# Will this change to a Trainium2 kernel pass its check?

The kernel runs 3 model parts in a row (gemma, jetmoe, whisper) on the 8 cores of one Trainium2 chip. It is written with Tile and Bass and kept as a source tree under src/, which a build step joins into one file. The check builds it, runs it in the instruction-level simulator with the race detector on, and compares the outputs with a reference. The source before the change passes.

## The change

~~~diff
--- a/src/common/exchange.py
+++ b/src/common/exchange.py
@@ -73,8 +73,9 @@
         every = [piece for parity in range(2) for _, pieces in moves(parity) for piece in pieces]
         self._sent(lane, EVERY_ENGINE, [src for _, src in every])
         self.announce((arrived, EVERY_ENGINE, [dst for dst, _ in every]))
-    def route(self, moves, engines, buffers):
-        arrived, lane = self.arrivals.pop(0), self._lane()
+    def route(self, moves, engines, buffers, lane=True):
+        arrived, lane = self.arrivals.pop(0), self._lane(lane)
+        how = {} if lane is None else {"local_sem": lane}
         for arm, rank in self.peers.arms():
             free, transfers = (1 << EVERY_ENGINE) - 1, []
             routes = [(*self.peers.reach(arm, receiver), receiver, pieces) for receiver, pieces in moves(rank)]
@@ -84,7 +85,7 @@
                 mine = sum(1 << e for e in mine)
                 free &= ~mine
                 transfers.append(self._transfer(to, mine, pieces, arrived))
-            self.cc.remote_dma_fused(transfers, local_sem=lane)
+            self.cc.remote_dma_fused(transfers, **how)
         (total,) = {sum(n for (r, _), n in engines.items() if r == rank) for rank in range(N_CORES)}
         assert {sum(n for (_, r), n in engines.items() if r == rank) for rank in range(N_CORES)} == {total}
         self._sent(lane, total, [src for rank in range(N_CORES) for _, pieces in moves(rank) for _, src in pieces])
--- a/src/jetmoe/ahead.py
+++ b/src/jetmoe/ahead.py
@@ -41,9 +41,10 @@
         k.last = turn(k.nc, [ps[:, a, :] for a in range(n)], blocks, k.const.ident)
         return lambda: copy(k.nc, "scalar", k.ahead_send[1][:].rearrange("p (n c) -> p n c", c=P), ps[:])
     return products
-def send_ahead(k, i):
+def send_ahead(k, i, lane):
     return k.ex.scatter(
-        k.ahead_recv[i][:], k.ahead_send[i][:], "R (u r) (S f) -> S (R r) u f", sizes=dict(u=UA), announce=False
+        k.ahead_recv[i][:], k.ahead_send[i][:], "R (u r) (S f) -> S (R r) u f", sizes=dict(u=UA), announce=False,
+        lane=lane,
     )
 def split_columns(rank):
     lo, hi, parts = rank * DSL, (rank + 1) * DSL, []
@@ -61,7 +62,7 @@
 def send_shared(k):
     def moves(rank):
         return [(to, [(k.s_ahead[:, there], k.s_send[:, 0, here])]) for to, there, here in split_columns(rank)]
-    return k.ex.route(moves, SPLIT_ENGINES, [k.s_ahead[:]])
+    return k.ex.route(moves, SPLIT_ENGINES, [k.s_ahead[:]], lane=False)
 def turned_pairs(k, m, tokens):
     ident = k.const.ident[0:tokens, 0:tokens]
     here = [(of[0:tokens, m:FIRST:2], ident) for of in (k.x_ahead, k.s_ahead)]
--- a/src/jetmoe/order.py
+++ b/src/jetmoe/order.py
@@ -112,8 +112,7 @@
     down_section(k, p)
 def send_first(k):
     k.tc.mark_branch_hint_location("overflow", "LikelyTaken")
-    k.ahead_sent = [send_ahead(k, 0)]
-    k.ex.settle()
+    k.ahead_sent = [send_ahead(k, 0, lane=False)]
 def fallback(k):
     with k.tc.If(k.overflows > 0, preferred_fallthrough_block=True, label="overflow"):
         recompute_dense(k)
@@ -127,7 +126,7 @@
     steps, rows = {}, {}
     def send_rest():
         background.settle()
-        k.ahead_sent.append(send_ahead(k, 1))
+        k.ahead_sent.append(send_ahead(k, 1, lane=True))
     def send(g):
         background.settle()
         rows[g] = send_rows(k, g)
~~~

## Review

The diff lets route and the scatter called in send_ahead run without a local semaphore lane, and drops k.ex.settle in send_first. The first question, from the hunk in src/common/exchange.py: what do _lane, _sent, scatter and announce do with a lane that is None or False?

~~~text
$ cat -n src/common/exchange.py | sed -n '1,80p'
1	import concourse.bass as bass
2	from concourse.kernels.custom_comms import collective
3	from src.common.base import ALL, ALU, N_CORES
4	from src.common.peers import Peers
5	RING = 51
6	EVERY_ENGINE = 16
7	class Net:
8	    def __init__(self, tc):
9	        self.tc, self.nc, self.peers, self.opened = tc, tc.nc, Peers(tc), 0
10	    def block(self, buffers, slots, stream):
11	        n = slots if self.opened else RING
12	        self.opened += 1
13	        return self.tc.collective(replica_groups=ALL, shared_outs=list(buffers), sems=n, stream=stream)
14	class Exchange:
15	    def __init__(self, net, buffers, sends, lanes, stream=None, tally=False):
16	        self.tc, self.nc, self.peers = net.tc, net.nc, net.peers
17	        self.block = net.block(buffers, sends + lanes, stream)
18	        self.cc = self.block.__enter__()
19	        slots = list(self.cc.sems)[-(sends + lanes) :]
20	        self.arrivals, self.lanes, self.tally = slots[:sends], slots[sends:], tally
21	        self.unread = []
22	        self.to_root = []
23	        self.at_root = []
24	    def _lane(self, wanted=True):
25	        if not wanted:
26	            return None
27	        lane = self.lanes.pop(0)
28	        self.lanes.append(lane)
29	        while not self.tally and any(u[0] is lane for u in self.unread):
30	            self._settle_oldest()
31	        return lane
32	    def _close(self):
33	        if self.block is not None:
34	            self.block.__exit__(None, None, None)
35	            self.block = None
36	    def _sent(self, lane, count, sources):
37	        self._close()
38	        if lane is not None:
39	            self.unread.append((lane, count, sources))
40	    @property
41	    def last_send(self):
42	        return self.cc.last_trigger
43	    def everyone(self, dst, src, announce=True, lane=True, **pattern):
44	        arrived, lane = self.arrivals.pop(0), self._lane(lane)
45	        how = {} if lane is None else {"local_sem": lane}
46	        inc = self.cc.remote_dma_broadcast_einops(dst, src, remote_sem=arrived, **how, **pattern)
47	        self._sent(lane, self.nc.gpsimd.remote_dma_broadcast_local_sem_inc, [src])
48	        if announce:
49	            self.announce((arrived, inc, [dst]))
50	        return arrived, inc, [dst]
51	    def scatter(self, dst, src, pattern, **how):
52	        return self.everyone(dst, src, rearrange=pattern, **how)
53	    def gather(self, dst, src):
54	        free = " ".join("abcd"[: len(src.shape) - 1])
55	        return self.everyone(dst, src, repeat=f"R p {free} -> S p R {free}")
56	    def announce(self, arrival):
57	        sem, inc, buffers = arrival
58	        self.cc.wait_inc(sem, inc, acquire=buffers)
59	    def _transfer(self, to, mask, pieces, arrived):
60	        pieces = [([src], [bass.Dst(dst, rid=to.rid, pnc=to.pnc, write_sem=arrived.sem)]) for dst, src in pieces]
61	        return bass.RemoteDMATransfer(dma_engine_mask=mask, pieces=pieces, alu_op=bass.HOSTGEN_ALU_COPY)
62	    def pair(self, moves):
63	        arrived, lane = self.arrivals.pop(0), self._lane()
64	        share = EVERY_ENGINE // len(moves(0))
65	        for arm, rank in self.peers.arms():
66	            transfers = []
67	            for n, (flip, pieces) in enumerate(moves(rank % 2)):
68	                to, mask = self.peers.reach(arm, rank ^ flip)
69	                mine = sum(1 << e for e in range(n * share, (n + 1) * share))
70	                assert mask & mine == mine, (arm.logical, mask)
71	                transfers.append(self._transfer(to, mine, pieces, arrived))
72	            self.cc.remote_dma_fused(transfers, local_sem=lane)
73	        every = [piece for parity in range(2) for _, pieces in moves(parity) for piece in pieces]
74	        self._sent(lane, EVERY_ENGINE, [src for _, src in every])
75	        self.announce((arrived, EVERY_ENGINE, [dst for dst, _ in every]))
76	    def route(self, moves, engines, buffers):
77	        arrived, lane = self.arrivals.pop(0), self._lane()
78	        for arm, rank in self.peers.arms():
79	            free, transfers = (1 << EVERY_ENGINE) - 1, []
80	            routes = [(*self.peers.reach(arm, receiver), receiver, pieces) for receiver, pieces in moves(rank)]
~~~

With lane None nothing enters self.unread, so no later settle tracks the source's read for that send. Route's lane=False does likewise. From those lines, what do the rest of route, settle and _settle_oldest do, and what source access does the settle wait on?

~~~text
$ cat -n src/common/exchange.py | sed -n '80,140p'
80	            routes = [(*self.peers.reach(arm, receiver), receiver, pieces) for receiver, pieces in moves(rank)]
81	            for to, mask, receiver, pieces in sorted(routes, key=lambda r: r[1].bit_count()):
82	                mine = [e for e in range(EVERY_ENGINE) if mask & free & 1 << e][: engines[rank, receiver]]
83	                assert len(mine) == engines[rank, receiver], (arm.logical, receiver)
84	                mine = sum(1 << e for e in mine)
85	                free &= ~mine
86	                transfers.append(self._transfer(to, mine, pieces, arrived))
87	            self.cc.remote_dma_fused(transfers, local_sem=lane)
88	        (total,) = {sum(n for (r, _), n in engines.items() if r == rank) for rank in range(N_CORES)}
89	        assert {sum(n for (_, r), n in engines.items() if r == rank) for rank in range(N_CORES)} == {total}
90	        self._sent(lane, total, [src for rank in range(N_CORES) for _, pieces in moves(rank) for _, src in pieces])
91	        return arrived, total, buffers
92	    def root(self, pieces, buffers, lane=True, own=False, wait=True):
93	        arrived, lane = self.arrivals.pop(0), self._lane(lane)
94	        if lane is not None:
95	            self.to_root.append((lane, [src for _, src in pieces(0)]))
96	        for arm, rank in self.peers.arms():
97	            to, mask = self.peers.reach(arm, 0)
98	            if rank or own:
99	                how = {} if lane is None else {"local_sem": lane}
100	                self.cc.remote_dma_fused([self._transfer(to, mask, pieces(rank), arrived)], **how)
101	            if not rank and wait:
102	                self._wait_at_root(arrived, own, mask, buffers)
103	        self._close()
104	        if not wait:
105	            self.at_root.append((arrived, own))
106	    def _wait_at_root(self, arrived, own, mask, buffers):
107	        increments = self.peers.root_increments + own * mask.bit_count()
108	        self.cc.wait_inc(arrived, increments, acquire=list(buffers))
109	    def root_arrived(self, buffers):
110	        for arm, rank in self.peers.arms():
111	            mask = self.peers.reach(arm, 0)[1]
112	            sent = [s for s, (_, own) in zip(self.to_root, self.at_root) if rank or own]
113	            for lane in {id(lane): lane for lane, _ in sent}.values():
114	                sources = [sources for other, sources in sent if other is lane]
115	                count = len(sources) * mask.bit_count()
116	                self.cc.wait_inc(lane, count, acquire_for_writing=sum(sources, []), block_collective=True)
117	            for arrived, own in () if rank else self.at_root:
118	                self._wait_at_root(arrived, own, mask, buffers)
119	        self.at_root, self.to_root = [], []
120	    def _settle_oldest(self):
121	        lane, count, sources = self.unread.pop(0)
122	        self.cc.wait_inc(lane, count, acquire_for_writing=sources, block_collective=True)
123	    def release(self, tile):
124	        while any(src.tensor.name == tile[:].tensor.name for u in self.unread for src in u[2]):
125	            self._settle_oldest()
126	    def settle(self):
127	        if self.tally and self.unread:
128	            sources = [src for u in self.unread for src in u[2]]
129	            self.unread = [(self.unread[0][0], sum(u[1] for u in self.unread), sources)]
130	        while self.unread:
131	            self._settle_oldest()
132	def sum_over_cores(tc, part, total):
133	    collective(tc, "AllReduce", ALU.add, ALL, ins=[part], outs=[total])
134	def gather_over_cores(tc, part, every):
135	    collective(tc, "AllGather", ALU.bypass, ALL, ins=[part], outs=[every])
~~~

The settle waits acquire each unread source for writing; a send without a lane leaves no entry in unread. From the diff's names: where are ahead_send, s_send, ahead_sent and the lanes of k.ex declared, written and sent in src, and who calls settle and send_shared?

~~~text
$ grep -rnE 'ahead_send|s_send\b|ahead_sent|s_sent|settle\(|release\(|send_first|send_shared|send_rest|Exchange\(|k\.ex\b *=|k\.last\b' src
src/jetmoe/down.py:60:        dst = k.ahead_send[0][:, first * P : (first + n) * P]
src/jetmoe/down.py:73:    done[p.ahead, len(AHEAD_BANKS)] = [k.ahead_send[0], *(k.ps[b] for b, _ in AHEAD_BANKS)]
src/jetmoe/fallback.py:139:        dve.tensor_tensor(columns, columns, k.s_send[:, b, :], ALU.add)
src/jetmoe/fallback.py:162:    for nothing in (k.s_ahead, k.s_send, k.weigh, k.weigh_ahead):
src/jetmoe/shared.py:58:        take = copy(nc, "scalar", k.s_send[:, b, :], shared_down_place(k))
src/jetmoe/shared.py:66:    return k.ex.scatter(sx, k.s_send[:, 1:TB, :], "R (S i) b f -> S (i b) R f", announce=False)
src/jetmoe/order.py:9:    collect_ahead, fill_table, make_spread, send_ahead, send_shared, sum_ahead, turn_rest,
src/jetmoe/order.py:84:    k.ex = Exchange(k.net, remote, sends=2 + 2 + len(k.ahead_recv) + N_GROUPS + len(more), lanes=4)
src/jetmoe/order.py:111:    k.ex.announce(send_shared(k))
src/jetmoe/order.py:113:def send_first(k):
src/jetmoe/order.py:115:    k.ahead_sent = [send_ahead(k, 0)]
src/jetmoe/order.py:116:    k.ex.settle()
src/jetmoe/order.py:123:    k.ex.announce(k.ahead_sent[0])
src/jetmoe/order.py:125:    k.ex_root = Exchange(k.net, [k.y[:]], sends=N_GROUPS * (TB - 1) + 1, lanes=1, stream="root")
src/jetmoe/order.py:128:    def send_rest():
src/jetmoe/order.py:129:        background.settle()
src/jetmoe/order.py:130:        k.ahead_sent.append(send_ahead(k, 1))
src/jetmoe/order.py:132:        background.settle()
src/jetmoe/order.py:134:    def send_shared_rows():
src/jetmoe/order.py:142:        k.ex.announce(k.ahead_sent[1])
src/jetmoe/order.py:148:    steps.update(send_rest=send_rest, send_shared=send_shared_rows, add_ahead=add_ahead, done=k.ex.settle)
src/jetmoe/plan.py:27:    lay("keep", hs=(2, [P, FSL]), s_send=[P, TB, DSL], sx=[P, D])
src/jetmoe/plan.py:34:    k.ahead_send = [k.tile("rows", "ahead0", [AHEAD, NEXT_D], at=at)]
src/jetmoe/plan.py:35:    k.ahead_send += [k.tile("rows", "ahead1", [AHEAD, D - NEXT_D], at=at + 2 * NEXT_D)]
src/jetmoe/routed.py:83:        (p.sent, TB): [k.s_send, k.hs_all, k.wsd],
src/jetmoe/ahead.py:41:        k.last = turn(k.nc, [ps[:, a, :] for a in range(n)], blocks, k.const.ident)
src/jetmoe/ahead.py:42:        return lambda: copy(k.nc, "scalar", k.ahead_send[1][:].rearrange("p (n c) -> p n c", c=P), ps[:])
src/jetmoe/ahead.py:46:        k.ahead_recv[i][:], k.ahead_send[i][:], "R (u r) (S f) -> S (R r) u f", sizes=dict(u=UA), announce=False
src/jetmoe/ahead.py:61:def send_shared(k):
src/jetmoe/ahead.py:63:        return [(to, [(k.s_ahead[:, there], k.s_send[:, 0, here])]) for to, there, here in split_columns(rank)]
src/jetmoe/ahead.py:76:            k.last = accumulate(k.nc, ps[:], pairs)
src/jetmoe/combine.py:11:            k.last = turn(k.nc, [ps[:, a, :] for a in range(n)], blocks, k.const.ident)
src/jetmoe/combine.py:28:            k.last = accumulate(k.nc, ps[:], pairs)
src/whisper/cross_kv.py:26:            k.last = turn(nc, [pt[:, a, :] for a in range(5)], blocks, k.const.ident)
src/whisper/cross_kv.py:36:            k.last = accumulate(nc, cell["ps"][:], pairs, start=half == 0, stop=half == 1)
src/whisper/cross_kv.py:65:            k.last = accumulate(nc, cell["ps"][:], pairs, start=half == 0, stop=half == 1)
src/whisper/order.py:46:    k.ex = Exchange(k.net, [tile[:] for tile in k.remote], sends=19, lanes=1, stream="whisper", tally=True)
src/whisper/order.py:96:    others["send_shared"]()
src/whisper/order.py:103:    k.background.settle()
src/whisper/order.py:111:    k.background.settle()
(62 lines in all)
~~~

The grep showed ahead_send[0] written in src/jetmoe/down.py near line 60 and handed to done at 73; s_send is written in src/jetmoe/shared.py line 58 and listed with p.sent at routed.py line 83. From order.py 84 to 148: in what order do send_shared and the section steps run?

~~~text
$ cat -n src/jetmoe/order.py | sed -n '76,155p'
76	    for b in (2, 3):
77	        sum_squares(k, b)
78	    for h in range(2):
79	        transpose_half(k, 3, h, "vector")
80	    norm_scales(k, 1)
81	def connect(k, more):
82	    remote = [k.hs_all, k.s_ahead, *k.ahead_recv, *k.y_recv]
83	    remote = [k.sx[0:OWN, :], *(tile[:] for tile in remote), *more]
84	    k.ex = Exchange(k.net, remote, sends=2 + 2 + len(k.ahead_recv) + N_GROUPS + len(more), lanes=4)
85	def before_routed(k):
86	    shared_products(k, 0)
87	    hs = [shared_activate(k, 0)]
88	    shared_products(k, 1)
89	    slot_scales_prepare(k)
90	    slot_scales(k)
91	    hs.append(shared_activate(k, 1))
92	    evacuate_gathered(k, (ND - 1,))
93	    shared_products(k, 2)
94	    shared_turn(k, 0, hs[0])
95	    evacuate_gathered(k, range(0, 4))
96	    shared_turn(k, 1, hs[1])
97	    hs.append(shared_activate(k, 2))
98	    evacuate_gathered(k, range(4, BLOCKS_BEFORE))
99	    shared_products(k, 3)
100	    shared_turn(k, 2, hs[2])
101	def routed(k):
102	    p = k.pipe
103	    keep_own_rows(k)
104	    gate_section(k, p)
105	    sent = shared_gather_send(k)
106	    load_window_starts(k)
107	    up_start_section(k, p)
108	    for arrival in sent:
109	        k.ex.announce(arrival)
110	    up_section(k, p)
111	    k.ex.announce(send_shared(k))
112	    down_section(k, p)
113	def send_first(k):
114	    k.tc.mark_branch_hint_location("overflow", "LikelyTaken")
115	    k.ahead_sent = [send_ahead(k, 0)]
116	    k.ex.settle()
117	def fallback(k):
118	    with k.tc.If(k.overflows > 0, preferred_fallthrough_block=True, label="overflow"):
119	        recompute_dense(k)
120	def handed(k, m, tokens):
121	    return turned_pairs(k, m, tokens)
122	def announce_ahead(k):
123	    k.ex.announce(k.ahead_sent[0])
124	def open_root(k):
125	    k.ex_root = Exchange(k.net, [k.y[:]], sends=N_GROUPS * (TB - 1) + 1, lanes=1, stream="root")
126	def others(k, background, bank):
127	    steps, rows = {}, {}
128	    def send_rest():
129	        background.settle()
130	        k.ahead_sent.append(send_ahead(k, 1))
131	    def send(g):
132	        background.settle()
133	        rows[g] = send_rows(k, g)
134	    def send_shared_rows():
135	        rows["shared"] = shared_rows_exchange(k)
136	    def add(g):
137	        if g == 0:
138	            k.ex.announce(rows["shared"])
139	        k.ex.announce(rows[g])
140	        background.play(sum_rows(k, g, bank))
141	    def add_ahead():
142	        k.ex.announce(k.ahead_sent[1])
143	        background.play(sum_ahead(k, bank))
144	    for g in range(N_GROUPS):
145	        steps[f"turn{g}"] = lambda g=g: background.play(turn_rows(k, g, bank))
146	        steps[f"send{g}"], steps[f"add{g}"] = (lambda g=g: send(g)), (lambda g=g: add(g))
147	    steps["turn_rest"] = lambda: background.play([turn_rest(k, bank)])
148	    steps.update(send_rest=send_rest, send_shared=send_shared_rows, add_ahead=add_ahead, done=k.ex.settle)
149	    return dict(steps, open_root=lambda: open_root(k))
150	def collections(k):
151	    parts = [lambda g=g, b=b: collect(k, g, b) for g in range(N_GROUPS) for b in range(1, TB)]
152	    return [lambda: collect_ahead(k), *parts]
153	def collected(k):
154	    k.ex_root.root_arrived([k.y[:]])
155	    look_back(k.nc, [k.y])
~~~

The same grep result pointed to src/jetmoe/down.py lines 60 and 73 as the places where ahead_send[0] is written and released. What does done hold for each key, and which tile is released at which semaphore, in the lines around these two?

~~~text
$ cat -n src/jetmoe/down.py | sed -n '18,85p'
18	def down_order(n):
19	    _, rows, col, cols = DOWN[n]
20	    groups = [GROUPS[g] for g in range(N_GROUPS) if COMPLETE[g] == n]
21	    spans = [range(first - col, first - col + count) for first, count in groups] or [range(cols)]
22	    return [(a, c) for span in spans for a in range(rows) for c in span]
23	def down_pieces(k, p, pieces, between=()):
24	    between, count = dict(between), 0
25	    seen = 0
26	    for n in pieces:
27	        row, _, col, cols = DOWN[n]
28	        piece = k.ring.take(k.nc.tensor, 2 * N_PIECES + n)
29	        order = down_order(n)
30	        ends = {sum(GROUPS[g]) - 1: p.full[g] for g in range(N_GROUPS - 1) if COMPLETE[g] == n}
31	        for a, c in order:
32	            fb, blk = row + a, col + c
33	            need = max(down_place(blk)[0], fb // PER_BANK) + 1
34	            if n <= COMPLETE[0] and need > seen:
35	                k.nc.tensor.wait_ge(p.upped, need)
36	                seen = need
37	            between.pop(count, lambda: None)()
38	            count += 1
39	            mm = down_matmul(k, piece[:, ts(a * cols + c, P)], fb, blk)
40	            sems = [ends[blk]] if fb == NF - 1 and blk in ends else []
41	            done = [p.spent] if n >= SPENT_FROM else [p.spent, k.ring.freed]
42	            p.signal(mm, *(sems + done * ((a, c) == order[-1])))
43	def cut_ahead(k, p, g, name):
44	    nc, b = k.nc, CUT_BANKS[g][name]
45	    at, n = DOWN_BANKS[b]
46	    getattr(nc, name).wait_ge(*((p.spent, len(DOWN)) if g == N_GROUPS - 1 else (p.full[g], 1)))
47	    last = copy(nc, name, k.ahead_cut[:, at : at + n, :], bank_view(k.ps[b], n, width=AHEAD))
48	    if g < len(AHEAD_BANKS):
49	        last.then_inc(p.ahead_cut[g], 1)
50	def turn_ahead(k, p, g):
51	    nc, (first, n) = k.nc, GROUPS[g]
52	    nc.tensor.wait_ge(p.ahead_cut[g], len(CUT_BANKS[g]))
53	    rows = k.ps[AHEAD_BANKS[g][0]][0:AHEAD, :].bitcast(BF16)
54	    blocks = [k.ahead_cut[:, first + a, :] for a in range(n)]
55	    turn(nc, [rows[:, ts(a, P)] for a in range(n)], blocks, k.const.ident, raises=(p, [p.ahead_turned]))
56	def copy_ahead(k, p, g, name):
57	    nc, (first, n), (b, engine) = k.nc, GROUPS[g], AHEAD_BANKS[g]
58	    if name == engine:
59	        getattr(nc, name).wait_ge(p.ahead_turned, g + 1)
60	        dst = k.ahead_send[0][:, first * P : (first + n) * P]
61	        copy(nc, name, dst, k.ps[b][0:AHEAD, :].bitcast(BF16)[:, 0 : n * P]).then_inc(p.ahead, 1)
62	def cut_windows(k, p, g, name):
63	    nc, b = k.nc, CUT_BANKS[g][name]
64	    at, n = DOWN_BANKS[b]
65	    for c in range(N_CORES):
66	        src = bank_view(k.ps[b], n)[:, :, bass.ds(k.start_of[c], WIN)].rearrange("p a (u r) -> p a u r", u=2)
67	        dst = k.yw[:, at : at + n, :, c, :]
68	        last = copy(nc, name, dst, src)
69	    last.then_inc(p.cut[g], 1)
70	def cut_done(k, p):
71	    done = {(p.cut[g], len(CUT_BANKS[g])): [k.ps[b] for b in CUT_BANKS[g].values()] for g in range(N_GROUPS)}
72	    done[p.cut[N_GROUPS - 1], len(CUT_BANKS[N_GROUPS - 1])] += [k.yw, k.ahead_cut, k.hid, k.const.ident]
73	    done[p.ahead, len(AHEAD_BANKS)] = [k.ahead_send[0], *(k.ps[b] for b, _ in AHEAD_BANKS)]
74	    for n in range(SPENT_FROM, len(DOWN)):
75	        done[p.spent, n + 1] = k.ring.holding(2 * N_PIECES + n, 2 * N_PIECES + n)
76	    return done
77	def down_section(k, p):
78	    with k.sections.timed("down", cut_done(k, p)):
79	        down_pieces(k, p, range(0, COMPLETE[0] + 1))
80	        turns = {at: lambda g=g: turn_ahead(k, p, g) for g, at in enumerate(CUT_TIME)}
81	        down_pieces(k, p, range(COMPLETE[0] + 1, len(DOWN)), turns)
82	        for name in ("vector", "scalar"):
83	            for g in (0, 1):
84	                cut_ahead(k, p, g, name)
85	            for g in (0, 1):
~~~

order.py 111 announces send_shared's arrival before down_section, and down.py 73 lists ahead_send[0] with p.ahead in the section's done. cut_done's dict goes to k.sections.timed: where is that defined, and which lines of src call send_first, fallback and announce_ahead?

~~~text
$ grep -rnE 'def timed|send_first|fallback\(|announce_ahead|collect_ahead|others\(|before_routed\(|routed\(k|open_root|root_arrived|collected\(|send_rest|recompute_dense' src
src/jetmoe/fallback.py:141:def recompute_dense(k):
src/jetmoe/order.py:9:    collect_ahead, fill_table, make_spread, send_ahead, send_shared, sum_ahead, turn_rest,
src/jetmoe/order.py:18:from src.jetmoe.fallback import overflow_counts, overflow_flag, overflow_limits, recompute_dense
src/jetmoe/order.py:38:    load_routed(k, 0, after)
src/jetmoe/order.py:85:def before_routed(k):
src/jetmoe/order.py:101:def routed(k):
src/jetmoe/order.py:113:def send_first(k):
src/jetmoe/order.py:117:def fallback(k):
src/jetmoe/order.py:119:        recompute_dense(k)
src/jetmoe/order.py:122:def announce_ahead(k):
src/jetmoe/order.py:124:def open_root(k):
src/jetmoe/order.py:126:def others(k, background, bank):
src/jetmoe/order.py:128:    def send_rest():
src/jetmoe/order.py:148:    steps.update(send_rest=send_rest, send_shared=send_shared_rows, add_ahead=add_ahead, done=k.ex.settle)
src/jetmoe/order.py:149:    return dict(steps, open_root=lambda: open_root(k))
src/jetmoe/order.py:152:    return [lambda: collect_ahead(k), *parts]
src/jetmoe/order.py:153:def collected(k):
src/jetmoe/order.py:154:    k.ex_root.root_arrived([k.y[:]])
src/jetmoe/ahead.py:80:def collect_ahead(k):
src/jetmoe/loads.py:12:def load_routed(k, part, after=None):
src/whisper/order.py:95:    others["open_root"]()
src/whisper/order.py:118:    others["send_rest"]()
src/schedule.py:14:        jetmoe.before_routed(j)
src/schedule.py:21:        whisper.cross_output(w, stores=lambda: jetmoe.collected(j))
src/schedule.py:51:    w.others = jetmoe.others(j, w.background, w.next_bank)
src/schedule.py:52:    jetmoe.send_first(j)
src/schedule.py:53:    jetmoe.fallback(j)
src/schedule.py:55:    whisper.take_input(w, j.ex, partial(jetmoe.handed, j), lambda: jetmoe.announce_ahead(j))
src/common/sections.py:11:    def timed(self, name, done):
src/common/exchange.py:109:    def root_arrived(self, buffers):
~~~

The list showed send_first at schedule.py 52 directly before fallback at 53, and k.sections.timed at src/common/sections.py 11. The dropped settle may have been needed before fallback touches s_send (fallback.py 139 adds it to columns, 162 lists it in a loop). What does timed do with a section's done dict?

~~~text
$ cat -n src/common/sections.py | sed -n '1,60p'
1	class Sections:
2	    def __init__(self, tc):
3	        self.tc, self.held = tc, {}
4	    def listed(self, kind, n):
5	        held = self.held.setdefault(kind, [])
6	        while len(held) < n:
7	            held.append(self.tc.alloc_semaphore(f"{kind}{len(held)}"))
8	        return held[:n]
9	    def counted(self, name, kind, n):
10	        return Section(self.tc, name, self.listed(kind, n))
11	    def timed(self, name, done):
12	        return self.tc.tile_critical(name=name, done={at: [tile[:] for tile in tiles] for at, tiles in done.items()})
13	class Signals:
14	    def __init__(self):
15	        self.owed = []
16	    def signal(self, instruction, *sems):
17	        queue = [*self.owed, *sems]
18	        if queue:
19	            instruction.then_inc(queue[0], 1)
20	        self.owed = queue[1:]
21	class Section:
22	    def __init__(self, tc, name, sems):
23	        self.tc, self.name, self.sems, self.done = tc, name, sems, {}
24	        self.count = [0] * len(sems)
25	    def __enter__(self):
26	        self.guard = self.tc.tile_critical(name=self.name, done=self.done)
27	        self.marker = self.guard.__enter__()
28	        return self
29	    def __exit__(self, *error):
30	        return self.guard.__exit__(*error)
31	    def mark(self, instruction, n, tiles=(), by=1):
32	        instruction.then_inc(self.sems[n], by)
33	        self.count[n] += by
34	        at = self.sems[n], self.count[n]
35	        self.done.setdefault(at, []).extend(tile[:] for tile in tiles)
36	        return at
37	    def wait(self, engine, *marks):
38	        for sem, value in marks:
39	            engine.wait_ge(sem, value)
~~~

sections.py showed that timed passes the done dict to tile_critical, and that Signals gives an instruction at most one increment; the code of neither names a tile, though the dict built at down.py 73 holds ahead_send[0], the source of the first scatter. What does the library, and its documentation, make of a remote DMA without local_sem?

~~~text
$ grep -rnE 'local_sem( is|:| =|=)|without a? ?local_sem|acquire_for_writing' lib/concourse
(library or docs, not printed)
~~~

The grep pointed to lib/concourse/tile_rust.pyi lines 672 and 828 and open_sends.py line 2; the last says of descriptor-ring resets that Tile's waits at them cover its own completion semaphores alone, not a kernel semaphore given as local_sem. From tile_rust.pyi around 672: when may Tile not use its own completion semaphore?

~~~text
$ cat -n lib/concourse/tile_rust.pyi | sed -n '650,725p'
(library or docs, not printed)
~~~

Lines 671-674 say that, among other exceptions, a Sync add_manual_dep does not make from_inst wait for the finish of a to_name that is a send with local_sem; with open_sends.py line 2, a send without it likely gets Tile's own completion wait. The dropped settle also covered any earlier send that kept its lane. Which exchange sends stand in src, with which lanes and sources, and where is settle called?

~~~text
$ grep -rnE 'ex(_root)?\.(everyone|scatter|gather|pair|route|root|release|settle)\(|lane=|ex\.(release|settle)|def shared_gather_send|def send_rows|def shared_rows_exchange' src
src/jetmoe/shared.py:43:def shared_gather_send(k):
src/jetmoe/shared.py:47:        sent.append(k.ex.everyone(k.hs_all[:, js, :], src, announce=False, lane=False, **how))
src/jetmoe/shared.py:64:def shared_rows_exchange(k):
src/jetmoe/shared.py:66:    return k.ex.scatter(sx, k.s_send[:, 1:TB, :], "R (S i) b f -> S (i b) R f", announce=False)
src/jetmoe/order.py:116:    k.ex.settle()
src/jetmoe/order.py:148:    steps.update(send_rest=send_rest, send_shared=send_shared_rows, add_ahead=add_ahead, done=k.ex.settle)
src/jetmoe/ahead.py:45:    return k.ex.scatter(
src/jetmoe/ahead.py:64:    return k.ex.route(moves, SPLIT_ENGINES, [k.s_ahead[:]])
src/jetmoe/ahead.py:86:    k.ex_root.root(pieces, [k.y[:]], own=True, wait=False)
src/jetmoe/combine.py:16:def send_rows(k, g):
src/jetmoe/combine.py:18:    return k.ex.scatter(k.y_recv[g][:], k.y_send[g][:], pattern, announce=False)
src/jetmoe/combine.py:35:    k.ex_root.root(
src/whisper/cross_attn.py:89:    k.ex.gather(k.CO[:], k.cmixO[:])
src/whisper/cross_attn.py:90:    k.ex.gather(k.CM[:], k.cmixC[:])
src/whisper/cross_kv.py:93:    k.ex.pair(moves)
src/whisper/cross_kv.py:101:    k.ex.pair(moves)
src/whisper/mlp.py:103:    k.ex.scatter(k.Y3[:], parts, "R (S s) f -> S (R s) f", sizes=dict(s=16))
src/whisper/mlp.py:115:    k.ex.root(lambda rank: [(k.OUT[:, rank, :], k.yc[:])], [k.OUT[:]], lane=False)
src/whisper/order.py:177:    k.ex.settle()
src/whisper/self_attn.py:32:    k.ex.pair(moves)
src/whisper/self_attn.py:78:    k.ex.gather(k.MO[:], k.mixO[:])
src/whisper/self_attn.py:80:    k.ex.everyone(k.MC[:], k.mixC[:], repeat="R (s q) t -> S (R s) q t", sizes=dict(s=16, q=2))
src/whisper/cross_query.py:24:    k.ex.pair(moves)
src/gemma/order.py:115:    k.ex.settle()
src/gemma/order.py:157:            k.ex.settle()
src/gemma/attention.py:41:    k.ex.gather(k.mixT[t][:], k.mix[t][:])
src/gemma/qkv.py:36:    k.ex.pair(lambda parity: [(flip, [(slots[parity], mine)]) for flip in (1, 0)])
src/gemma/oproj.py:24:    k.ex.gather(k.h_main[t][:].rearrange("p (R j) q -> p R j q", j=2), a[:])
src/gemma/oproj.py:26:    k.ex.everyone(k.h_rest[t][:], b[:], repeat="R i j q -> S (R i) j q")
src/common/exchange.py:43:    def everyone(self, dst, src, announce=True, lane=True, **pattern):
src/common/exchange.py:92:    def root(self, pieces, buffers, lane=True, own=False, wait=True):
~~~

src/jetmoe/shared.py 47 already sends into parts of hs_all with lane=False, so the two changed sends are, of the k.ex sends up to send_first's settle, the ones whose lanes the old settle covered. The earlier hit at src/jetmoe/plan.py 27-35 lays s_send and ahead0: in which regions, and which other tiles are laid there?

~~~text
$ cat -n src/jetmoe/plan.py | sed -n '8,72p'
8	)
9	MINE2 = 16384
10	AHEAD_AT = 1920
11	KEEP_JUNK = 16384
12	RECV_AT = 18368
13	WEIGH_AT = 20832
14	def place_tiles(k):
15	    lay, groups = partial(k.space.lay, k), range(N_GROUPS)
16	    lay("xT", xT=[P, ND, T])
17	    lay("ws", ws=[P, 2, ND, FSL])
18	    k.free("xT", "ws")
19	    lay("x", F32, sg=[P, NF, CAP])
20	    k.free("x")
21	    lay("x", y=[P, TB, D])
22	    lay("xT", hid=[P, NF, CAP])
23	    k.y_send = [k.tile("ws", f"y_send{g}", [P, 2, group_width(g)]) for g in groups]
24	    lay("rows", hT=[P, ND, CAP], hsT=[P, 2, T], hs_last=[P, FSL])
25	    lay("keep", wsd=[P, FSJ, DSL])
26	    lay("keep", F32, sg_s=[P, FSL], sg_last=[P, FSL])
27	    lay("keep", hs=(2, [P, FSL]), s_send=[P, TB, DSL], sx=[P, D])
28	    k.junk = k.tile("keep", "junk", [P, D], at=KEEP_JUNK)
29	    lay("early", gates=[P, TB, E])
30	    k.ring = Ring(k.tc, [k.tile("ring", f"ring{i}", [P, PIECE]) for i in range(RING)])
31	    at = AHEAD_AT
32	    k.ahead_cut = k.tile("rows", "ahead_cut", [P, ND, AHEAD], at=at)
33	    at += 2 * ND * AHEAD
34	    k.ahead_send = [k.tile("rows", "ahead0", [AHEAD, NEXT_D], at=at)]
35	    k.ahead_send += [k.tile("rows", "ahead1", [AHEAD, D - NEXT_D], at=at + 2 * NEXT_D)]
36	    k.ahead_recv = [k.tile("keep", "ahead_recv0", [P, UA, FIRST], at=RECV_AT)]
37	    k.ahead_recv += [k.tile("keep", "ahead_recv1", [P, UA, REST], at=RECV_AT + 2 * UA * FIRST)]
38	    k.weigh_ahead = k.tile("keep", "weigh_ahead", [P, UA, P], at=WEIGH_AT)
39	    k.x_ahead = k.tile("keep", "x_ahead", [P, DSL], at=WEIGH_AT + 2 * UA * P)
40	    k.ahead_out = k.tile("keep", "ahead_out", [P, DSL], at=WEIGH_AT + 2 * UA * P + 2 * DSL)
41	    lay("hs_all", hs_all=[P, FSJ, T])
42	    k.yw = k.tile("hs_all", "yw", [P, ND, 2, N_CORES, 16], at=0)
43	    k.s_ahead = k.tile("keep", "s_ahead", [P, DSL], at=WEIGH_AT + 2 * UA * P + 4 * DSL)
44	    k.pair = k.tile("keep", "pair", [2 * OWN, OWN], at=WEIGH_AT + 2 * UA * P + 6 * DSL)
45	    k.y_recv = [k.tile("recv", f"y_recv{g}", [P, 2, group_width(g)]) for g in groups]
46	    k.mine = [
47	        k.tile(region, f"mine{g}", [OWN, group_width(g)], at=at)
48	        for g, (region, at) in enumerate((("mine0", 0), ("mine1", 0), ("x", MINE2)))
49	    ]
50	    k.ps = [k.bank(i, [P, 512]) for i in range(N_BANKS)]
51	    k.pipe = Pipeline(k)
52	def block_place(bank, slot):
53	    return bank[:, slot * STRIDE : slot * STRIDE + CAP]
54	def bank_view(bank, n, at=0, width=CAP):
55	    return bank[:, 0 : n * STRIDE].rearrange("p (a s) -> p a s", s=STRIDE)[:, :, at : at + width]
56	class Pipeline(Signals):
57	    def __init__(self, k):
58	        super().__init__()
59	        alloc = k.tc.alloc_semaphore
60	        for name in ("blocks", "gated", "upped", "filled", "taken", "ahead_turned"):
61	            setattr(self, name, alloc(name))
62	        self.full, self.ahead_cut = ([alloc(f"{n}{g}") for g in range(N_GROUPS - 1)] for n in ("full", "ahead_cut"))
63	        steps = k.sections.listed("step", 6 + N_GROUPS)
64	        self.started, self.tile3, self.summed, self.sent, self.spent, self.ahead, *self.cut = steps
~~~

plan.py gives rows to ahead_cut, ahead0, ahead1, hT, hsT and hs_last, and keep to s_send; nothing there shows a writer of ahead0 after its send. The earlier grep pointed to lib/concourse/tile_rust.pyi line 828. For the route's branch arms and the overflow branch, what end of a send without local_sem does Tile wait for?

~~~text
$ cat -n lib/concourse/tile_rust.pyi | sed -n '796,850p'
(library or docs, not printed)
~~~

Lines 826-829 of tile_rust.pyi say that strict_bb_all_engine_barrier does not await the completion of a send that was given a local_sem; they do not spell out the arm's end, so that wait is likely, not shown. The question for the check: does the changed kernel run without a race or a blocked wait?

## Verdict

1. The change: send_shared and the first send_ahead drop local_sem, and send_first drops k.ex.settle. The send of ahead1 keeps a lane. 2. Before: _sent put both sends into unread (exchange.py 36-39), and settle waited on their lanes with acquire_for_writing (120-131) before fallback (schedule.py 52-53). shared_gather_send already used lane=False (shared.py 47), so settle covered no other k.ex send that the greps showed. 3. Now: _lane returns None (25-26), so no lane is taken, and unread lacks these sources. open_sends.py line 2 and tile_rust.pyi 671-674 and 826-829 leave the completion of a send that was given a local_sem out of three waits (Tile's at a descriptor-ring reset, a Sync add_manual_dep on the send, the strict barrier); without it, Tile's own completion likely guards the sources. 4. Hazard, source overwritten: fallback.py 139 and 162 touch s_send in fallback, the step after send_first, on its overflow branch. The likely guard is step 3; the wait at the arms' end was not shown, so this is open. 5. Hazard, lane counts: a reused lane is settled first (29-30), and the two sends add to no lane. Closed. 6. Hazard, arrivals: both sends still pop an arrival, and order.py 111 and 123 still announce them. Closed. 7. Hazard, blocked order: Signals owes an increment to a later matmul (sections.py 16-20, down.py 42). A wait for a send's end on the tensor engine could hold it back; Tile's placement of that wait was not read. Open, and the weightiest risk; it likely comes out well, since send_shared is issued before the down section (order.py 111-112).

Forecast: passes.

## The check

~~~text
tile_stack_gemma_jetmoe_whisper.py: 52 modules, 3339 lines
Relative error of output 0 in the simulator: 7.891e-03
Relative error of output 1 in the simulator: 8.938e-03
Relative error of output 2 in the simulator: 9.926e-03
1 passed
~~~

## What the pass rests on

The check passed, so the two sends without local_sem and without settle ran without a reported race. The earlier grep pointed to lib/concourse/open_sends.py line 2. What does this module check about a send with local_sem?

~~~text
$ cat -n lib/concourse/open_sends.py | sed -n '1,80p'
(library or docs, not printed)
~~~

The module judges a send whose local_sem is one that some send within a TileContext uses, provided that Tile scheduled it or that it outlives the critical section, or the code outside any context, from which it came: it refuses a descriptor-ring reset (REBASE) that may come before such a send has read the rings; its line 27 gives DMAHOSTGEN as the prefix that marks Tile's completion semaphores. Sources of the two sends lie in rows and keep (plan.py 27 and 34). Which lines of src lay later tiles in those regions or free them?

~~~text
$ grep -rnE '"(rows|keep)"|def lay|def free|reuse_waits|REBASE|rebase' src
src/jetmoe/dispatch.py:12:        k.mean_square, k.rstd = (k.tile("keep", n, [P, TB], F32) for n in ("mean_square", "rstd"))
src/jetmoe/dispatch.py:38:    hi = k.tile("keep", "rs_hi", [P, TB])
src/jetmoe/dispatch.py:39:    lo = k.tile("keep", "rs_lo", [P, TB])
src/jetmoe/dispatch.py:47:    k.slot_rstd = k.tile("keep", "slot_rstd", [P, CAP], F32)
src/jetmoe/owners.py:26:    k.starts = k.tile("keep", "starts", [1, E + 1], I32)
src/jetmoe/owners.py:42:    k.mask_own = k.tile("keep", "mask_own", [OWN, E])
src/jetmoe/owners.py:45:    k.own_pos = k.tile("keep", "own_pos", [OWN, 2, E], F32)
src/jetmoe/owners.py:50:    ext = k.tile("keep", "ext", [OWN, E], F32)
src/jetmoe/owners.py:52:    loc = k.tile("keep", "loc", [OWN, E], F32)
src/jetmoe/owners.py:54:    r1 = k.tile("keep", "r1", [OWN, E], F32)
src/jetmoe/owners.py:56:    weight = k.tile("keep", "weight", [OWN, E], F32)
src/jetmoe/owners.py:58:    k.q = k.tile("keep", "q", [OWN, 2, E, 16])
src/jetmoe/owners.py:66:    k.weigh = k.tile("keep", "weigh", [P, 2, OWN])
src/jetmoe/fallback.py:16:    k.groups = k.tile("keep", "groups", [P, 2, n])
src/jetmoe/fallback.py:23:    k.limit = k.tile("keep", "limit", [n, 1], F32)
src/jetmoe/fallback.py:29:    over = k.tile("keep", "over", [n, E + 1], F32)
src/jetmoe/fallback.py:32:    k.over = k.tile("keep", "over16", [n, 1])
src/jetmoe/fallback.py:38:    k.flag = k.tile("keep", "flag", [1, 1], I32)
src/jetmoe/fallback.py:47:        self.rows = tile("x", "rows", [P, 512], F32)
src/jetmoe/plan.py:24:    lay("rows", hT=[P, ND, CAP], hsT=[P, 2, T], hs_last=[P, FSL])
src/jetmoe/plan.py:25:    lay("keep", wsd=[P, FSJ, DSL])
src/jetmoe/plan.py:26:    lay("keep", F32, sg_s=[P, FSL], sg_last=[P, FSL])
src/jetmoe/plan.py:27:    lay("keep", hs=(2, [P, FSL]), s_send=[P, TB, DSL], sx=[P, D])
src/jetmoe/plan.py:28:    k.junk = k.tile("keep", "junk", [P, D], at=KEEP_JUNK)
src/jetmoe/plan.py:32:    k.ahead_cut = k.tile("rows", "ahead_cut", [P, ND, AHEAD], at=at)
src/jetmoe/plan.py:34:    k.ahead_send = [k.tile("rows", "ahead0", [AHEAD, NEXT_D], at=at)]
src/jetmoe/plan.py:35:    k.ahead_send += [k.tile("rows", "ahead1", [AHEAD, D - NEXT_D], at=at + 2 * NEXT_D)]
src/jetmoe/plan.py:36:    k.ahead_recv = [k.tile("keep", "ahead_recv0", [P, UA, FIRST], at=RECV_AT)]
src/jetmoe/plan.py:37:    k.ahead_recv += [k.tile("keep", "ahead_recv1", [P, UA, REST], at=RECV_AT + 2 * UA * FIRST)]
src/jetmoe/plan.py:38:    k.weigh_ahead = k.tile("keep", "weigh_ahead", [P, UA, P], at=WEIGH_AT)
src/jetmoe/plan.py:39:    k.x_ahead = k.tile("keep", "x_ahead", [P, DSL], at=WEIGH_AT + 2 * UA * P)
src/jetmoe/plan.py:40:    k.ahead_out = k.tile("keep", "ahead_out", [P, DSL], at=WEIGH_AT + 2 * UA * P + 2 * DSL)
src/jetmoe/plan.py:43:    k.s_ahead = k.tile("keep", "s_ahead", [P, DSL], at=WEIGH_AT + 2 * UA * P + 4 * DSL)
src/jetmoe/plan.py:44:    k.pair = k.tile("keep", "pair", [2 * OWN, OWN], at=WEIGH_AT + 2 * UA * P + 6 * DSL)
src/gemma/norm.py:6:    gain = k.tile("keep", name, shape, F32)
src/gemma/order.py:116:    k.rows["z"] = k.tile("keep", "rows_z", [P, P], F32, at=XS_AT)
src/gemma/plan.py:19:    lay("keep", ga_raw=[P, KD], xs=[P, NT, COLS], gm_raw=[P, 2], gr_raw=[16, 2], junk=[P, COLS], x1=[P, NT, COLS])
src/gemma/plan.py:20:    lay("keep", F32, sx=[P, NT], sx_eps=[P, NT], ra=[P, NT], r2=[P, NT, P], diag=[P, P], gate=[P, 3, P])
src/gemma/plan.py:21:    lay("keep", F32, st=(2, [P, 8]), shares=(NT, [P, 8]), r=(NT, [P, 8]))
src/gemma/plan.py:22:    lay("keep", x1T=(NT, [P, 2, P]), x1rT=(NT, [16, 2, P]), gelu=(2, [P, 3, P]), up=(2, [P, 3, P]))
(51 lines in all)
~~~

The printed 40 of 51 lines show rows holding ahead0 and ahead1 at different offsets, and no later tile on ahead0's bytes. A source read that nothing awaits would matter at the next write there. Which regions and tiles does whisper lay after jetmoe?

~~~text
$ grep -rnE 'lay\(|\.tile\(|free\(|region|space' src/whisper
src/whisper/cross_attn.py:11:        k.c_mx, k.c_nm = (k.tile("work", n, [120, 2], F32) for n in ("c_mx", "c_nm"))
src/whisper/cross_attn.py:12:        k.c_sum = k.tile("work", "c_sum", [120, 3], F32)
src/whisper/cross_attn.py:13:        k.PT = k.tile("wide", "PT", [P, 12, 240])
src/whisper/cross_attn.py:26:    k.P.append(k.tile("wide", f"P{j}", [120, 2 * HF]))
src/whisper/cross_attn.py:49:        k.c_rl = k.tile("work", "c_rl", [120, 2], F32)
src/whisper/cross_attn.py:50:        k.c_R = k.tile("work", "c_R", [120, 2, T])
src/whisper/cross_attn.py:51:        k.c_RC = k.tile("work", "c_RC", [120, TC])
src/whisper/cross_attn.py:64:    k.norm = k.tile("work", "norm", [P, T + TC], F32)
src/whisper/cross_attn.py:84:    k.cmixO = k.tile("work", "cmixO", [P, T])
src/whisper/cross_attn.py:85:    k.cmixC = k.tile("work", "cmixC", [64, TC])
src/whisper/cross_kv.py:12:    k.space.lay(k, "memT", memT=[P, NK, HF])
src/whisper/cross_kv.py:13:    k.space.lay(k, "remote", kn=[P, 2 * HF], kco=[P, HF], vn=[P, NF, 320])
src/whisper/cross_kv.py:14:    k.space.lay(k, "remote", F32, b_ckf=[P, 3])
src/whisper/mlp.py:15:        k.upGB = k.tile("work", "upGB", [P, NM, 2], F32)
src/whisper/mlp.py:21:    k.res3 = k.tile("work", "res3", [T, CW], F32)
src/whisper/mlp.py:27:    bc = k.tile("work", "ln3_bc", [P, 2, T], F32)
src/whisper/mlp.py:28:    dg = k.tile("work", "ln3_dg", [T, 2, 2, T])
src/whisper/mlp.py:29:    k.hid = k.tile("work", "hid", [P, NM, T])
src/whisper/mlp.py:30:    pre = k.tile("work", "pre", [P, NM, T], F32)
src/whisper/mlp.py:54:    st = k.tile("work", "ln3_tot", [T, 4], F32)
src/whisper/mlp.py:58:    rstd = k.tile("work", "ln3_rstd", [T, 1], F32)[:]
src/whisper/mlp.py:79:    k.y3 = k.tile("work", "y3", [P, NK, T])
src/whisper/mlp.py:109:    k.yc = k.tile("work", "yc", [T, CW])
src/whisper/project.py:23:    st, k.junk = k.early_tile("x0_st", [T, 2], F32), k.tile("work", "junk", [T, T], F32)
src/whisper/project.py:28:    scaled_res = k.tile("work", name + "_g", [80, 2, T], F32)
src/whisper/project.py:34:        final = k.tile("work", name + "_f", [80, 2, T], F32)
src/whisper/project.py:52:    half = k.tile("work", name + "h", [80, 2, T])
src/whisper/project.py:65:    raw = k.tile("work", name + "r", [80, 2, T])
src/whisper/project.py:69:    st = k.tile("work", name + "_st", [T, 2], F32)
src/whisper/project.py:72:    full = k.tile("work", name + "f", [80, 2, T], F32)
src/whisper/plan.py:4:    k.space.lay(k, "x", X0=[P, NK, T])
src/whisper/plan.py:5:    k.space.lay(k, "x", F32, ST0=[T, NC, 2])
src/whisper/plan.py:13:    k.space.lay(k, "remote", **shapes)
src/whisper/plan.py:14:    k.space.lay(k, "remote", F32, ST1=[T, NC, 2], ST2=[T, NC, 2])
src/whisper/vectors.py:9:    k.mask = k.tile("first", "mask", [T, T])
src/whisper/vectors.py:11:    k.second = k.tile("first", "second", [1, 2])
src/whisper/vectors.py:14:    k.row_of = k.tile("first", "row_of", [2, 2, T])
src/whisper/vectors.py:17:    k.space.lay(k, "first", QA=[P, 120], QB=[P, 120], QC=[P, 120])
src/whisper/vectors.py:22:    k.every16 = k.tile("first", "every16", [P, 16])
src/whisper/vectors.py:33:    k.space.lay(k, "first", sel=[120, 2, 128], tok=[120, 2, T], tokC=[120, TC])
(63 lines in all)
~~~

The printed lines show whisper tiles in work, wide, memT, remote, first, x and early (early_tile, project.py 23), none of them over ahead0 in rows by name. The send of ahead0 likely rests on having no lane, so Tile counts its end itself. Does the kernel fail if that send takes a lane of k.ex again and its wait stays away?

With lane=False the first send_ahead takes no lane, so dropping settle leaves no increments on a lane without a wait, and Tile likely waits on its own completion semaphore. The patch gives the send a lane and empties unread (exchange.py 21 and 39), so _lane at 29-30 finds nothing to settle when that lane comes round again. A later send on this lane adds to the same semaphore, and the earlier increments can meet its wait.

~~~diff
--- a/src/jetmoe/order.py
+++ b/src/jetmoe/order.py
@@ -112,7 +112,8 @@
     down_section(k, p)
 def send_first(k):
     k.tc.mark_branch_hint_location("overflow", "LikelyTaken")
-    k.ahead_sent = [send_ahead(k, 0, lane=False)]
+    k.ahead_sent = [send_ahead(k, 0, lane=True)]
+    k.ex.unread.clear()
 def fallback(k):
     with k.tc.If(k.overflows > 0, preferred_fallthrough_block=True, label="overflow"):
         recompute_dense(k)
~~~

The kernel likely fails with a semaphore race on the reused lane, since increments of the ahead0 send can meet the wait for a later send; a refusal by the build over open increments is the second possibility.

~~~text
tile_stack_gemma_jetmoe_whisper.py: 52 modules, 3340 lines
E   ValueError: the descriptor rings are reset (REBASE) at I-7364 in basic block tile_context_88_test_tile_stack_gemma_jetmoe_whisper_if_I-7359_true while send I-7358 (src/common/exchange.py:46) may still read them: it counts on its own local_sem, and GpSimd has not waited for that count on every path. Bacc also resets ahead of the first send in or after a branch or loop that sends. Wait on GpSimd ahead of the reset (wait_inc(..., block_collective=True), or nc.gpsimd.wait_ge in a critical section), outside any branch or loop that the send is not in, and hold that order with tc.add_manual_dep. If a hand-written loop waits at its top, wait once more behind it. A wait in a tc.For_i counts if constant bounds give the loop a trip. dma_reset does not wait for sends
1 failed
~~~

## Why

Before the change, settle waited on the lanes of send_shared and the first send_ahead (exchange.py 120-131) ahead of fallback. The change drops that settle and gives both sends no local_sem; it passed. The try put only the ahead0 send back on a lane and cleared unread, leaving no wait on that lane before the next branch. The build refused a REBASE in that branch: the send of exchange.py 46 counts on its own local_sem, and GpSimd had not waited for that count on every path. The semaphore race guessed first did not come: the build stopped at the reset. The runs isolate neither send_shared nor what guards s_send and ahead0.

In these runs the first send_ahead held with a lane and a settle before the branch, or with neither, and failed with a lane and no wait before it.

Read before the verdict: src/common/exchange.py:1-80, src/common/exchange.py:80-140, src/jetmoe/order.py:76-155, src/jetmoe/down.py:18-85, src/common/sections.py:1-60, lib/concourse/tile_rust.pyi:650-725, src/jetmoe/plan.py:8-72, lib/concourse/tile_rust.pyi:796-850.
